# Will this change to a Trainium2 kernel pass its check?

The kernel runs 3 model parts in a row (stable3, qwenmoe, mobilellm) on the 8 cores of one Trainium2 chip. It is written with Tile and Bass and kept as a source tree under src/, which a build step joins into one file. The check builds it, runs it in the instruction-level simulator with the race detector on, and compares the outputs with a reference. The source before the change passes.

## The change

~~~diff
--- a/src/common/consts.py
+++ b/src/common/consts.py
@@ -1,34 +1,34 @@
 import numpy as np
-WIDTHS = {"ident": 128, "eighth": 96, "same32": 128, "ones": 128, "fold12": 32, "fold6": 128, "spread4": 128,
-          "lift": 128, "own6": 6, "rows18": 108}
+MAIN = {"ident": 128, "same32": 128, "lift": 128, "fold12": 32, "own6": 6}
+SMALL = {"fold6": 128, "rows18": 108, "spread4": 128}
+MADE = {"ones": 128, "eighth": 96}
 AT, WIDTH = {}, 0
-for _name, _w in WIDTHS.items():
-    AT[_name] = WIDTH
+for _name, _w in (MAIN | SMALL | MADE).items():
+    AT[_name] = (WIDTH, _w)
     WIDTH += _w
+MAIN_W, SMALL_W = sum(MAIN.values()), sum(SMALL.values())
 PLACE = 138
-def table():
-    p = np.arange(128)[:, None]
-    q = np.arange(128)[None, :]
-    t = {"ident": p == q}
-    t["eighth"] = (p == q) * 0.125
-    t["same32"] = (p % 32 == q % 32) & (p % 32 < 12)
-    t["ones"] = p >= 0 * q
-    t["fold12"] = (p // 48 * 6 + p % 6 == q) & (p < 96)
-    t["fold6"] = (p % 6 == q % 32) & (p < 48)
-    t["spread4"] = p == q // 32
+def tables():
+    p, q = np.arange(128)[:, None], np.arange(128)[None, :]
     up = (p // 64 == q // 64) & (p % 64 == q % 64 - 32)
     down = (p // 64 == q // 64) & (p % 64 == q % 64 + 32)
-    t["lift"] = up * 1.0 - down * 1.0
-    t["own6"] = p // 18 == q
-    t["rows18"] = (p % 6 == q // 18) & (p < 48)
-    cols = [np.broadcast_to(t[n], (128, 128))[:, :w] for n, w in WIDTHS.items()]
-    c = np.arange(PLACE)[None, :]
-    r = p % 32
-    for n in range(4):
-        cols.append((p // 32 == n) & (r < 12) & (c == 42 + r // 6 * 48 + r % 6))
-    return np.ascontiguousarray(np.concatenate(cols, axis=1).astype(np.float32))
+    t = {
+        "ident": p == q,
+        "same32": (p % 32 == q % 32) & (p % 32 < 12),
+        "lift": up * 1.0 - down * 1.0,
+        "fold12": (p // 48 * 6 + p % 6 == q) & (p < 96),
+        "own6": p // 18 == q,
+        "fold6": p % 6 == q % 32,
+        "rows18": p % 6 == q // 18,
+        "spread4": p == q // 32,
+    }
+    main = np.concatenate([t[n][:, :w] for n, w in MAIN.items()], axis=1)
+    small = np.concatenate([t[n][:48, :w] for n, w in SMALL.items()], axis=1)
+    r, c = np.arange(12)[:, None], np.arange(PLACE)[None, :]
+    place = c == 42 + r // 6 * 48 + r % 6
+    return [np.ascontiguousarray(a.astype(np.float32)) for a in (main, small, place)]
 def embed(kit):
-    kit.table = kit.nc.inline_tensor(table(), name="table")
-    kit.c32 = {n: kit.mem["tab32"][:, a:a + WIDTHS[n]] for n, a in AT.items()}
-    kit.c16 = {n: kit.mem["tab16"][:, a:a + WIDTHS[n]] for n, a in AT.items()}
+    kit.tables = [kit.nc.inline_tensor(t, name=f"table{i}") for i, t in enumerate(tables())]
+    kit.c32 = {n: kit.mem["tab32"][:, a:a + w] for n, (a, w) in AT.items()}
+    kit.c16 = {n: kit.mem["tab16"][:, a:a + w] for n, (a, w) in AT.items()}
 
--- a/src/common/vectors.py
+++ b/src/common/vectors.py
@@ -1,4 +1,4 @@
-from src.common.consts import WIDTH
+from src.common.consts import MAIN_W, SMALL_W
 from src.common.kit import ALU, ds
 from src.common.lines import section
 SPREAD, TURN, GATES = 0, 1, 2
@@ -6,6 +6,7 @@
     nc, ins, mem, small = kit.nc, kit.ins, kit.mem, kit.lines["small"]
     rows = mem["rows"]
     for dst, src in (
+        (mem["tab32"][:48, MAIN_W:MAIN_W + SMALL_W], kit.tables[1][:, :]),
         (rows[0:4, 0:512], ins["qwenmoe_g_m"].rearrange("(n f) -> n f", n=4)),
         (rows[0:1, 512:656], ins["mobilellm_g_a"].rearrange("(o f) -> o f", o=1)),
         (rows[0:1, 656:800], ins["mobilellm_g_m"].rearrange("(o f) -> o f", o=1)),
@@ -14,9 +15,15 @@
         (mem["gates_in"][:], ins["qwenmoe_gates"][:, :]),
     ):
         small.inc(nc.scalar.dma_start(out=dst, in_=src), 16)
+def made(kit):
+    nc, mem, pool = kit.nc, kit.mem, kit.lines["pool"]
+    nc.gpsimd.memset(kit.c32["ones"], 1.0)
+    nc.gpsimd.memset(kit.c16["ones"], 1.0)
+    pool.wait(nc.gpsimd, pool.inc(nc.gpsimd.memset(mem["place32"][:], 0.0)))
     core = nc.gpsimd.partition_id()
-    placed = kit.table[:, WIDTH:].rearrange("p (n c) -> p n c", n=4)[:, :, ds(42 - core * 6, 96)]
-    kit.lines["place"].inc(nc.gpsimd.dma_start(out=mem["place32"][:], in_=placed), 16)
+    for n in range(4):
+        op = nc.gpsimd.dma_start(out=mem["place32"][32 * n:32 * n + 12, n, :], in_=kit.tables[2][:, ds(42 - core * 6, 96)])
+        kit.lines["place"].inc(op, 16)
 def spread(kit):
     nc, mem, lines = kit.nc, kit.mem, kit.lines
     pe, act, dve, pool = (lines[n] for n in ("pe", "act", "dve", "pool"))
@@ -50,7 +57,7 @@
         dve.inc(nc.vector.tensor_tensor(out=mem["turn"][:], in0=parts[:, 0], in1=parts[:, 1], op=ALU.add))
         pe.wait(nc.scalar, third)
         act.inc(nc.scalar.copy(out=mem["gates"][:].rearrange("p e t -> p (e t)"), in_=bank[GATES][:, 0:288]))
-        lines["place"].wait(nc.scalar, 16)
+        lines["place"].wait(nc.scalar, lines["place"].total)
         act.inc(nc.scalar.copy(out=mem["place"][:], in_=mem["place32"][:]))
         for line in (act, dve):
             for name in ("rows", "gates_in", "gain2", "turn", "turn_parts", "ga", "gm", "gates", "place", "place32", "tab16", "tab32"):
--- a/src/stable3/layer.py
+++ b/src/stable3/layer.py
@@ -1,20 +1,21 @@
 from src.common import vectors
-from src.common.consts import WIDTH
+from src.common.consts import MAIN_W
 from src.common.lines import section
 from src.stable3 import down, gate_up, norm
 def run(kit, upto):
     nc, mem, lines = kit.nc, kit.mem, kit.lines
     with section(kit, "stable3") as sec:
         kit.x_ready = lines["xin"].inc(nc.sync.dma_start(out=mem["x_all"][:], in_=kit.ins["stable3_x"][:, :]), 16)
-        lines["tab"].inc(nc.sync.dma_start(out=mem["tab32"][:], in_=kit.table[:, 0:WIDTH]), 16)
+        lines["tab"].inc(nc.sync.dma_start(out=mem["tab32"][:, 0:MAIN_W], in_=kit.tables[0][:, :]), 16)
         for i, name in enumerate(("stable3_g_m", "stable3_b_m")):
             src = kit.ins[name].rearrange("(c f) -> c f", c=5)
             lines["vin"].inc(nc.scalar.dma_start(out=mem["vec_in"][5 * i:5 * i + 5, :], in_=src), 16)
         pool = lines["pool"]
         pool.wait(nc.gpsimd, pool.inc(nc.gpsimd.memset(mem["minus_half"][:], -0.5)))
         kit.stream.issue("st_down3")
+        vectors.load(kit)
         std = norm.stats(kit)
-        vectors.load(kit)
+        vectors.made(kit)
         for name in ("out0", "out1", "out1b", "out2"):
             sec.ends(pool, pool.inc(nc.gpsimd.memset(mem[name][:], 0.0)), mem[name])
         vec = norm.gains(kit)
@@ -32,5 +33,5 @@
                 sec.ends(line, line.total, mem.bank[b])
         for name in ("rows", "gates_in"):
             sec.ends(lines["small"], lines["small"].total, mem[name])
-        sec.ends(lines["place"], 16, mem["place32"])
+        sec.ends(lines["place"], lines["place"].total, mem["place32"])
 
--- a/src/stable3/norm.py
+++ b/src/stable3/norm.py
@@ -1,3 +1,4 @@
+from src.common.consts import MAIN_W, SMALL_W
 from src.common.flip import flip
 from src.common.kit import ACT, ALU
 from src.common.rms import inv_root
@@ -7,13 +8,19 @@
     pe, act, dve = kit.lines["pe"], kit.lines["act"], kit.lines["dve"]
     kit.lines["tab"].wait(nc.scalar, 16)
     kit.lines["vin"].wait(nc.tensor, 32)
-    act.wait(nc.tensor, act.inc(nc.scalar.copy(out=mem["tab16"][:], in_=mem["tab32"][:])))
+    act.inc(nc.scalar.copy(out=mem["tab16"][:, 0:MAIN_W], in_=mem["tab32"][:, 0:MAIN_W]))
+    made = act.inc(nc.scalar.mul(kit.c16["eighth"], kit.c32["ident"][:, 0:96], 0.125))
+    act.wait(nc.tensor, made)
     op, ps = flip(kit, VEC, [mem["vec_in"][:, j:512:J] for j in range(J)], 10)
     pe.wait(nc.scalar, pe.inc(op))
     for v in range(2):
         src = ps[:, 0:40].rearrange("p (j v c) -> p v c j", j=J, v=2)[:, v]
         op = nc.scalar.copy(out=mem["vec1f"][:, v, :].rearrange("p (c j) -> p c j", j=J), in_=src)
-    return act.inc(op)
+    ready = act.inc(op)
+    kit.lines["small"].wait(nc.scalar, kit.lines["small"].total)
+    small = slice(MAIN_W, MAIN_W + SMALL_W)
+    act.inc(nc.scalar.copy(out=mem["tab16"][:48, small], in_=mem["tab32"][:48, small]))
+    return ready
 def stats(kit):
     nc, dve = kit.nc, kit.lines["dve"]
     x, st = kit.mem["x_all"], kit.mem["stat"]
~~~

## Review

The diff splits the constant table: SMALL columns fill 48 rows only, MADE columns are made by engines, and eighth is written in c16 alone. Starting from the names c16, c32, tab16 and tab32 in its hunks: which lines of src/ read or write these tables, and with which row ranges?

~~~text
$ grep -rnE 'c16|c32|tab16|tab32|place32|kit\.table|WIDTH' src
src/qwenmoe/layer.py:22:        ends(sec, shown, *(mem[t] for t in ("ht2", "silu2", "tmp2", "hid2", "gates", "part2", "place", "y0", "gain2", "tab16")), *mem.bank)
src/qwenmoe/head.py:16:            mm = fold(kit, mem.bank[b], kit.c16["fold12"][:96, :], parts, 256)
src/qwenmoe/head.py:22:        summed = pe.inc(nc.tensor.matmul(mem.bank[SUM][:, 0:1], lhsT=kit.c32["same32"], rhs=st[:, 40:41], start=True, stop=True))
src/qwenmoe/head.py:35:        ends(sec, shown, *(mem[t] for t in ("got1", "sq2", "stat", "y0", "h2", "h2t", "tab16", "tab32", "gain2", "minus_half")),
src/stable3/down.py:7:        along(kit, [mem.bank[b][:96, :]], kit.c16["eighth"][:96, 0:96], [mem["x_all"][:, 512 * n:512 * n + 512]], True, False)
src/stable3/norm.py:10:    act.wait(nc.tensor, act.inc(nc.scalar.copy(out=mem["tab16"][:], in_=mem["tab32"][:])))
src/stable3/layer.py:2:from src.common.consts import WIDTH
src/stable3/layer.py:9:        lines["tab"].inc(nc.sync.dma_start(out=mem["tab32"][:], in_=kit.table[:, 0:WIDTH]), 16)
src/stable3/layer.py:29:            for name in ("x_all", "stat", "z1", "ht1", "silu1", "hid1", "part1", "tab16", "tab32", "vec_in", "vec1f", "minus_half"):
src/stable3/layer.py:35:        sec.ends(lines["place"], 16, mem["place32"])
src/stable3/rest.py:17:        along(kit, [ps], kit.c16["eighth"][:96, 0:96], [mem["x_all"][:, MAIN:]], True, False)
src/stable3/rest.py:23:        ends(sec, shown, mem["x_all"], mem["hid1"], mem["tab16"], mem["gain2"], mem["part_o"], mem.bank[0], mem.bank[BANK])
src/mobilellm/queries.py:9:    gq, qk, sel = mem["gq"], mem["qk"], kit.c16["fold6"][:48, 0:32]
src/mobilellm/queries.py:15:    nc.tensor.matmul(mem.bank[SS][:32, 0:1], lhsT=kit.c32["fold6"][:48, 0:32], rhs=squares, start=True, stop=True)
src/mobilellm/queries.py:16:    summed = pe.inc(nc.tensor.matmul(mem.bank[SS][:108, 1:2], lhsT=kit.c32["rows18"][:48, :], rhs=squares, start=True, stop=True))
src/mobilellm/mlp.py:13:    total = pe.inc(nc.tensor.matmul(mem.bank[SUM][:48, 0:1], lhsT=mem["ss_all"][:], rhs=kit.c32["ones"][:8, 0:1], start=True, stop=True))
src/mobilellm/mlp.py:17:    return dve.inc(nc.vector.tensor_scalar(out=mem["rdiag"][:], in0=kit.c32["ident"][:48, 0:48], scalar1=st[:48, 51:52], scalar2=None, op0=ALU.mult))
src/mobilellm/mlp.py:29:            spread = kit.lines["pe"].inc(nc.tensor.matmul(mem.bank[SCALE][:, 0:48], lhsT=kit.c32["ones"][:48, :], rhs=mem["rdiag"][:],
src/mobilellm/mlp.py:59:        names = ("h4a", "h4b", "ss_all", "stat", "minus_half", "rdiag", "r4", "gate4", "up4", "silu4", "hid4", "part4", "gain2", "tab16", "tab32")
src/mobilellm/project.py:13:                                  rhs=kit.c16["ident"][:48, 0:48], start=r == 0, stop=r == 7)
src/mobilellm/project.py:34:                mms = along(kit, [mem.bank[SQ][:48, 0:1]], mem["sq3"][:rows, i, :], [kit.c32["ones"][:rows, 0:1]], i == 0, i == 1)
src/mobilellm/project.py:56:        ends(sec, shown, *(mem[t] for t in ("gotf", "xt", "xg", "sq3", "pq", "ga", "gain2", "tab16", "tab32")),
src/mobilellm/finish.py:8:            nc.tensor.matmul(mem.bank[SUM][:48, first:first + rows], lhsT=mem["x2"][:rows, i, :], rhs=kit.c32["ident"][:rows, 0:rows],
src/mobilellm/finish.py:11:            mm = nc.tensor.matmul(mem.bank[SUM][:48, 0:144], lhsT=kit.c16["ident"][:48, 0:48], rhs=mem["got4"][:, r, :], start=False, stop=r == 7,
src/mobilellm/finish.py:15:        for name in ("got4", "x2", "y2", "tab16", "tab32"):
src/mobilellm/attend.py:40:        names = ("gq", "stat", "qk", "v_new", "qt", "turn", "sparse", "kt", "p", "pb", "pt", "dg", "pn", "mt", "gain2", "tab16", "tab32", "minus_half")
src/mobilellm/softmax.py:31:    diag = dve.inc(nc.vector.tensor_scalar(out=mem["dg"][:], in0=kit.c16["ident"][:108, 0:108], scalar1=p[:, NEW:NEW + 1], scalar2=st[:108, 52:53],
src/mobilellm/softmax.py:40:    spread = pe.inc(nc.tensor.matmul(mem.bank[PN][:SEQ, 0:108], lhsT=kit.c16["own6"][:108, :], rhs=mem["dg"][:], start=True, stop=True))
src/mobilellm/out.py:31:            mm = nc.tensor.matmul(mem.bank[SUM][0:1, 0:48], lhsT=kit.c32["ones"][:rows, 0:1], rhs=sq[:rows, i, :], start=i == 0, stop=i == 1)
src/mobilellm/out.py:34:        for name in ("mt_all", "xt", "x2", "pay", "sq4", "gm", "ss_row", "tab32"):
src/mobilellm/keys.py:20:                                                 kit.c16["ident"][:96, 0:96], tile_position=(0, 64 * g))
src/mobilellm/keys.py:30:        ends(sec, shown, mem["kt"], mem["tab16"], *(mem.bank[b] for b in KEY_FLIP))
src/common/flip.py:8:        op = kit.nc.tensor.transpose(ps[:cols, at:at + width], view, kit.c16["ident"][:rows, 0:width])
src/common/warm.py:3:        kit.nc.tensor.matmul(kit.mem.bank[bank][:], lhsT=kit.c16["ident"], rhs=kit.mem["gain2"][:], start=True, stop=True)
src/common/outputs.py:8:        mm = fold(kit, ps, kit.c16["fold12"][:96, :], [mem[got][:, first + width * n:first + width * n + width] for n in range(blocks)], width)
src/common/outputs.py:10:        ends(sec, shown, mem[name], mem[got], mem["tab16"], ps)
src/common/arena.py:2:from src.common.consts import WIDTH
src/common/arena.py:5:    "tab32": ([128, WIDTH], F32), "tab16": ([128, WIDTH], BF16), "place": ([128, 4, 96], BF16), "minus_half": ([128, 12], F32),
src/common/arena.py:27:        "place32": (4480, [128, 4, 96], F32),
src/common/consts.py:2:WIDTHS = {"ident": 128, "eighth": 96, "same32": 128, "ones": 128, "fold12": 32, "fold6": 128, "spread4": 128,
(59 lines in all)
~~~

The grep lists readers of the tables: SMALL names are sliced to 48 rows in queries.py, eighth is read as c16 in down.py and rest.py, and place32 sits at arena.py:27. The lines printed, 40 of 59, include none of src/common/vectors.py, so its reads do not show. How does src/common/vectors.py, changed by the diff, read the tables and what does it wait for?

~~~text
$ cat -n src/common/vectors.py | sed -n '1,62p'
1	from src.common.consts import WIDTH
2	from src.common.kit import ALU, ds
3	from src.common.lines import section
4	SPREAD, TURN, GATES = 0, 1, 2
5	def load(kit):
6	    nc, ins, mem, small = kit.nc, kit.ins, kit.mem, kit.lines["small"]
7	    rows = mem["rows"]
8	    for dst, src in (
9	        (rows[0:4, 0:512], ins["qwenmoe_g_m"].rearrange("(n f) -> n f", n=4)),
10	        (rows[0:1, 512:656], ins["mobilellm_g_a"].rearrange("(o f) -> o f", o=1)),
11	        (rows[0:1, 656:800], ins["mobilellm_g_m"].rearrange("(o f) -> o f", o=1)),
12	        (rows[0:1, 800:832], ins["mobilellm_cos"][:, :]),
13	        (rows[0:1, 832:864], ins["mobilellm_sin"][:, :]),
14	        (mem["gates_in"][:], ins["qwenmoe_gates"][:, :]),
15	    ):
16	        small.inc(nc.scalar.dma_start(out=dst, in_=src), 16)
17	    core = nc.gpsimd.partition_id()
18	    placed = kit.table[:, WIDTH:].rearrange("p (n c) -> p n c", n=4)[:, :, ds(42 - core * 6, 96)]
19	    kit.lines["place"].inc(nc.gpsimd.dma_start(out=mem["place32"][:], in_=placed), 16)
20	def spread(kit):
21	    nc, mem, lines = kit.nc, kit.mem, kit.lines
22	    pe, act, dve, pool = (lines[n] for n in ("pe", "act", "dve", "pool"))
23	    rows, c16, c32, bank = mem["rows"], kit.c16, kit.c32, mem.bank
24	    with section(kit, "vectors") as sec:
25	        lines["small"].wait(nc.tensor, lines["small"].total)
26	        first = pe.inc(nc.tensor.matmul(bank[SPREAD][:], lhsT=c16["spread4"][:4, :], rhs=rows[0:4, 0:512], start=True, stop=True))
27	        one = c16["ident"][0:1, 0:1]
28	        for v in range(2):
29	            for i, (at, n) in enumerate(((0, 128), (128, 16))):
30	                at += 512 + 144 * v
31	                nc.tensor.matmul(bank[TURN][:n, 64 + 2 * v + i:65 + 2 * v + i], lhsT=rows[0:1, at:at + n], rhs=one, start=True, stop=True)
32	        second = pe.inc(nc.tensor.matmul(bank[TURN][:, 0:64], lhsT=c16["ones"][0:1, :], rhs=rows[0:1, 800:864], start=True, stop=True))
33	        for e in range(3):
34	            mm = nc.tensor.matmul(bank[GATES][:, 96 * e:96 * e + 96], lhsT=mem["gates_in"][:, e:e + 1].broadcast_to([96, 128]),
35	                                  rhs=c16["ident"][:96, 0:96], start=True, stop=True)
36	        third = pe.inc(mm)
37	        pe.wait(nc.scalar, first)
38	        act.inc(nc.scalar.copy(out=mem["gain2"][:], in_=bank[SPREAD][:]))
39	        pe.wait(nc.vector, second)
40	        parts = mem["turn_parts"]
41	        for k, name in enumerate(("ident", "lift")):
42	            angle = bank[TURN][:, 32 * k:32 * k + 32].rearrange("p (o f) -> p o f", o=1).broadcast_to([128, 4, 32])
43	            made = nc.vector.tensor_tensor(out=parts[:, k].rearrange("p (n f) -> p n f", n=4), in0=c32[name].rearrange("p (n f) -> p n f", n=4),
44	                                           in1=angle, op=ALU.mult)
45	        made = dve.inc(made)
46	        for v, name in enumerate(("ga", "gm")):
47	            for i, n in enumerate((128, 16)):
48	                nc.vector.tensor_copy(out=mem[name][:n, i:i + 1], in_=bank[TURN][:n, 64 + 2 * v + i:65 + 2 * v + i])
49	        dve.wait(nc.vector, made)
50	        dve.inc(nc.vector.tensor_tensor(out=mem["turn"][:], in0=parts[:, 0], in1=parts[:, 1], op=ALU.add))
51	        pe.wait(nc.scalar, third)
52	        act.inc(nc.scalar.copy(out=mem["gates"][:].rearrange("p e t -> p (e t)"), in_=bank[GATES][:, 0:288]))
53	        lines["place"].wait(nc.scalar, 16)
54	        act.inc(nc.scalar.copy(out=mem["place"][:], in_=mem["place32"][:]))
55	        for line in (act, dve):
56	            for name in ("rows", "gates_in", "gain2", "turn", "turn_parts", "ga", "gm", "gates", "place", "place32", "tab16", "tab32"):
57	                sec.ends(line, line.total, mem[name])
58	            for b in (SPREAD, TURN, GATES):
59	                sec.ends(line, line.total, bank[b])
~~~

Lines 25-32 show spread making nc.tensor wait on small before reading c16 spread4, ident and ones; the diff fills spread4 by a scalar copy and ones by gpsimd memsets. Hazard one: those reads may lack a wait on act or pool. From the layer.py hunk: where does spread run against norm and pool, and what ends place32?

~~~text
$ cat -n src/stable3/layer.py | sed -n '1,36p'
1	from src.common import vectors
2	from src.common.consts import WIDTH
3	from src.common.lines import section
4	from src.stable3 import down, gate_up, norm
5	def run(kit, upto):
6	    nc, mem, lines = kit.nc, kit.mem, kit.lines
7	    with section(kit, "stable3") as sec:
8	        kit.x_ready = lines["xin"].inc(nc.sync.dma_start(out=mem["x_all"][:], in_=kit.ins["stable3_x"][:, :]), 16)
9	        lines["tab"].inc(nc.sync.dma_start(out=mem["tab32"][:], in_=kit.table[:, 0:WIDTH]), 16)
10	        for i, name in enumerate(("stable3_g_m", "stable3_b_m")):
11	            src = kit.ins[name].rearrange("(c f) -> c f", c=5)
12	            lines["vin"].inc(nc.scalar.dma_start(out=mem["vec_in"][5 * i:5 * i + 5, :], in_=src), 16)
13	        pool = lines["pool"]
14	        pool.wait(nc.gpsimd, pool.inc(nc.gpsimd.memset(mem["minus_half"][:], -0.5)))
15	        kit.stream.issue("st_down3")
16	        std = norm.stats(kit)
17	        vectors.load(kit)
18	        for name in ("out0", "out1", "out1b", "out2"):
19	            sec.ends(pool, pool.inc(nc.gpsimd.memset(mem[name][:], 0.0)), mem[name])
20	        vec = norm.gains(kit)
21	        ready = norm.features(kit, std, vec)
22	        up_done = gate_up.matmuls(kit, ready)
23	        down.seed(kit)
24	        hid = gate_up.hidden(kit, up_done)
25	        done = down.matmuls(kit, hid)
26	        down.store(kit, done)
27	        kit.stream.issue(upto)
28	        for line in (lines["act"], lines["dve"]):
29	            for name in ("x_all", "stat", "z1", "ht1", "silu1", "hid1", "part1", "tab16", "tab32", "vec_in", "vec1f", "minus_half"):
30	                sec.ends(line, line.total, mem[name])
31	            for b in range(8):
32	                sec.ends(line, line.total, mem.bank[b])
33	        for name in ("rows", "gates_in"):
34	            sec.ends(lines["small"], lines["small"].total, mem[name])
35	        sec.ends(lines["place"], 16, mem["place32"])
~~~

Lines 16-24 run stats, load, the out memsets, gains, features, matmuls, seed and hidden in stable3, but no line shows spread being called; the old line 35 ended place32 at 16. Line 20 shows gains before features, so the vector and table waits sit in src/stable3/norm.py. What does norm.py make PE wait for after gains?

~~~text
$ cat -n src/stable3/norm.py | sed -n '1,62p'
1	from src.common.flip import flip
2	from src.common.kit import ACT, ALU
3	from src.common.rms import inv_root
4	from src.stable3.config import CHUNKS, FLIP, J, VEC
5	def gains(kit):
6	    nc, mem = kit.nc, kit.mem
7	    pe, act, dve = kit.lines["pe"], kit.lines["act"], kit.lines["dve"]
8	    kit.lines["tab"].wait(nc.scalar, 16)
9	    kit.lines["vin"].wait(nc.tensor, 32)
10	    act.wait(nc.tensor, act.inc(nc.scalar.copy(out=mem["tab16"][:], in_=mem["tab32"][:])))
11	    op, ps = flip(kit, VEC, [mem["vec_in"][:, j:512:J] for j in range(J)], 10)
12	    pe.wait(nc.scalar, pe.inc(op))
13	    for v in range(2):
14	        src = ps[:, 0:40].rearrange("p (j v c) -> p v c j", j=J, v=2)[:, v]
15	        op = nc.scalar.copy(out=mem["vec1f"][:, v, :].rearrange("p (c j) -> p c j", j=J), in_=src)
16	    return act.inc(op)
17	def stats(kit):
18	    nc, dve = kit.nc, kit.lines["dve"]
19	    x, st = kit.mem["x_all"], kit.mem["stat"]
20	    kit.lines["xin"].wait(nc.vector, kit.x_ready)
21	    for c in range(CHUNKS):
22	        last = nc.vector.bn_stats(out=st[:96, 2 + 6 * c:8 + 6 * c], in_=x[:, 512 * c:512 * c + 512])
23	    dve.wait(nc.vector, dve.inc(last))
24	    done = dve.inc(nc.vector.bn_aggr(out=st[:96, 32:34], in_=st[:96, 2:32]))
25	    dve.wait(nc.vector, done)
26	    nc.vector.tensor_scalar(out=st[:96, 0:1], in0=st[:96, 32:33], scalar1=0.0, scalar2=None, op0=ALU.add)
27	    return inv_root(kit, st[:96, 1:2], st[:96, 33:34], st[:96, 34:35], 1)
28	def features(kit, std, vec_ready):
29	    nc, mem = kit.nc, kit.mem
30	    pe, dve, act = kit.lines["pe"], kit.lines["dve"], kit.lines["act"]
31	    x, z, st, ht, vec = mem["x_all"], mem["z1"], mem["stat"], mem["ht1"], mem["vec1f"]
32	    ready = []
33	    kit.lines["pool"].wait(nc.vector, std)
34	    zs = [dve.inc(nc.vector.tensor_scalar(out=z[:, 512 * c:512 * c + 512], in0=x[:, 512 * c:512 * c + 512], scalar1=st[:96, 0:1],
35	                                          scalar2=st[:96, 1:2], op0=ALU.subtract, op1=ALU.mult)) for c in range(CHUNKS)]
36	    for c in range(CHUNKS):
37	        dve.wait(nc.tensor, zs[c])
38	        if c == 4:
39	            ready[0][0].wait(nc.tensor, ready[0][1])
40	        op, ps = flip(kit, FLIP[c % 4], [z[:, 512 * c + j:512 * c + 512:J] for j in range(J)], 96)
41	        flipped = pe.inc(op)
42	        eng, line = ((nc.vector, dve), (nc.scalar, act))[c % 2]
43	        pe.wait(eng, flipped)
44	        if c < 2:
45	            act.wait(eng, vec_ready)
46	        for j in range(J):
47	            k = J * c + j
48	            src = ps[:, 96 * j:96 * j + 96]
49	            if line is dve:
50	                op = nc.vector.tensor_scalar(out=ht[:, k, :], in0=src, scalar1=vec[:, 0, k:k + 1], scalar2=vec[:, 1, k:k + 1],
51	                                             op0=ALU.mult, op1=ALU.add)
52	            else:
53	                op = nc.scalar.activation(out=ht[:, k, :], in_=src, func=ACT.Identity, scale=vec[:, 0, k:k + 1], bias=vec[:, 1, k:k + 1])
54	        ready.append((line, line.inc(op)))
55	    return ready
~~~

Norm.py lines 10 and 37-45 show PE waiting on the table copy, then on dve for z; the act counts of features go into the ready list returned at line 55. The small copy returns no count to PE. From lines.py, imported in the layer.py hunk: what do inc, wait, total and section do, and may a count stand for earlier work?

~~~text
$ cat -n src/common/lines.py | sed -n '1,60p'
1	from contextlib import contextmanager
2	class Line:
3	    def __init__(self, tc, name):
4	        self.sem = tc.alloc_semaphore(name)
5	        self.name = name
6	        self.total = 0
7	        self.entry = 0
8	    def inc(self, inst, n=1):
9	        inst.then_inc(self.sem, n)
10	        self.total += n
11	        return self.total
12	    def wait(self, engine, count):
13	        engine.wait_ge(self.sem, max(0, count - self.entry))
14	class Section:
15	    def __init__(self):
16	        self.done = {}
17	    def ends(self, line, count, *tensors):
18	        self.done.setdefault((line.sem, count - line.entry), []).extend(t[:] for t in tensors)
19	@contextmanager
20	def section(kit, name):
21	    for line in kit.lines.values():
22	        line.entry = line.total
23	    kit.stream.begin()
24	    sec = Section()
25	    with kit.tc.tile_critical(name=name, done=sec.done):
26	        yield sec
27	        kit.stream.ends(sec)
28	        for line in kit.lines.values():
29	            if line.total > line.entry:
30	                sec.done.setdefault((line.sem, line.total - line.entry), [])
~~~

Lines.py 12-13 and 22 subtract the entry total, so the small wait at the head of spread becomes zero and later sections rest on the done lists; layer.py 28-30 ends tab16 and tab32 on act and dve without pool. Hazard two: gpsimd memsets of ones go unlisted. Which lines use gpsimd or pool, or call spread, rest or section?

~~~text
$ grep -rnE 'gpsimd|pool|spread\(|with section|\.issue\(|rest\.|tile_critical' src
src/qwenmoe/layer.py:8:    with section(kit, "qwenmoe") as sec:
src/qwenmoe/layer.py:10:            sec.ends(lines["pool"], lines["pool"].inc(nc.gpsimd.memset(mem[name][:], 0.0)), mem[name])
src/qwenmoe/layer.py:11:        kit.stream.issue(upto)
src/qwenmoe/layer.py:25:    with section(kit, f"qw_rest{some[0]}") as sec:
src/qwenmoe/head.py:10:    pe, act, dve, pool = (lines[n] for n in ("pe", "act", "dve", "pool"))
src/qwenmoe/head.py:12:    with section(kit, "qw_head") as sec:
src/qwenmoe/head.py:25:        pool.wait(nc.vector, rstd)
src/stable3/norm.py:33:    kit.lines["pool"].wait(nc.vector, std)
src/stable3/layer.py:7:    with section(kit, "stable3") as sec:
src/stable3/layer.py:13:        pool = lines["pool"]
src/stable3/layer.py:14:        pool.wait(nc.gpsimd, pool.inc(nc.gpsimd.memset(mem["minus_half"][:], -0.5)))
src/stable3/layer.py:15:        kit.stream.issue("st_down3")
src/stable3/layer.py:19:            sec.ends(pool, pool.inc(nc.gpsimd.memset(mem[name][:], 0.0)), mem[name])
src/stable3/layer.py:27:        kit.stream.issue(upto)
src/stable3/rest.py:14:    with section(kit, "st_rest") as sec:
src/mobilellm/queries.py:44:    nc, mem, st, pool = kit.nc, kit.mem, kit.mem["stat"], kit.lines["pool"]
src/mobilellm/queries.py:45:    pool.wait(nc.vector, rooted)
src/mobilellm/queries.py:47:    pool.wait(nc.scalar, rooted)
src/mobilellm/mlp.py:12:    pe, dve, pool = (kit.lines[n] for n in ("pe", "dve", "pool"))
src/mobilellm/mlp.py:16:    pool.wait(nc.vector, rooted)
src/mobilellm/mlp.py:53:    with section(kit, "mo_mlp") as sec:
src/mobilellm/project.py:47:    with section(kit, "mo_project") as sec:
src/mobilellm/project.py:49:        stream.issue(upto, hold=(kit.lines["pe"], folded))
src/mobilellm/finish.py:6:    with section(kit, "mo_finish") as sec:
src/mobilellm/attend.py:33:    with section(kit, "mo_attend") as sec:
src/mobilellm/out.py:10:    with section(kit, "mo_out") as sec:
src/mobilellm/out.py:17:                    stream.issue(upto, hold=(pe, pe.inc(mm)))
src/mobilellm/keys.py:7:    with section(kit, "mo_keys") as sec:
src/schedule.py:20:            + stable3_rest.loads(ins) + mobilellm_config.loads_project(ins) + mobilellm_config.loads_past(ins, "k") + b[:1]
src/schedule.py:25:    kit.lines = {name: Line(tc, name) for name in ("xin", "tab", "vin", "small", "place", "pe", "act", "dve", "pool")}
src/schedule.py:36:    vectors.spread(kit)
src/schedule.py:41:    stable3_rest.run(kit)
src/common/outputs.py:6:    with section(kit, f"rows_{name}") as sec:
src/common/lines.py:25:    with kit.tc.tile_critical(name=name, done=sec.done):
src/common/rms.py:3:    nc, dve, pool = kit.nc, kit.lines["dve"], kit.lines["pool"]
src/common/rms.py:6:    dve.wait(nc.gpsimd, var)
src/common/rms.py:7:    return pool.inc(nc.gpsimd.tensor_tensor(out=out, in0=scratch, in1=kit.mem["minus_half"][:rows, 0:1], op=ALU.pow))
src/common/vectors.py:17:    core = nc.gpsimd.partition_id()
src/common/vectors.py:19:    kit.lines["place"].inc(nc.gpsimd.dma_start(out=mem["place32"][:], in_=placed), 16)
src/common/vectors.py:20:def spread(kit):
(42 lines in all)
~~~

The grep shows spread called at schedule.py:36 and in stable3, besides Pool's own wait at layer.py:14, no pool wait but norm.py:33 on std, so no line printed for that section hands the ones memsets to PE. Place32 is ended on place, whose DMAs follow the pool wait. In lib/concourse: where is tile_critical, with its done list, defined?

~~~text
$ grep -rnE 'tile_critical|done_sem|critical_done|done=|CriticalSection|class .*Critical' lib/concourse
(library or docs, not printed)
~~~

The grep pointed to lib/concourse/tile_rust.pyi line 849 for the definition of tile_critical. Whether PE in spread waits for the pool memset of ones or the place DMAs decides hazard two. From that definition: which engines wait at entry for a section's tensors?

~~~text
$ cat -n lib/concourse/tile_rust.pyi | sed -n '847,926p'
(library or docs, not printed)
~~~

Of tile_critical those lines gave only the signature, with its done argument, so which engines wait at entry stays open. The docs folder may state the rule. From that name, in docs: what is said of done, and of the engines that wait when a later section touches a tensor that is named?

~~~text
$ grep -rnE 'done=|done list|`done`|critical' docs
(library or docs, not printed)
~~~

The docs grep answers in part: where more than one key lists a tile, every one of these values has to be reached before the tile counts as done with, and each value is relative to the entry of its section; it pointed to docs/trainium-docs/programming-models/02-tile.md lines 118-160. From there: does each engine wait for the listed tiles that its own body uses, and what becomes of a write whose count is not listed with its tile?

~~~text
$ cat -n docs/trainium-docs/programming-models/02-tile.md | sed -n '116,172p'
(library or docs, not printed)
~~~

Line 153 of the page says that, with done=, code behind a section waits for the value listed with a tile when it depends on what the body did with that tile; line 168 leaves it to the kernel to list values at which its tiles are finished. Layer.py 28-30 lists tab16 on act and dve, so the pool memset of ones is uncovered unless PE learns of it otherwise. From schedule.py:36: what runs between stable3 and spread, and what is the stream?

~~~text
$ cat -n src/schedule.py | sed -n '1,60p'
1	from concourse.engine_type import EngineType
2	from src.common import consts, outputs, vectors
3	from src.common.arena import Arena
4	from src.common.exchange import Exchange, mine_pieces, row_pieces
5	from src.common.kit import Kit
6	from src.common.lines import Line
7	from src.common.stream import Stream
8	from src.mobilellm import attend, finish, keys, mlp, out, project
9	from src.mobilellm import config as mobilellm_config
10	from src.mobilellm.config import MINE
11	from src.qwenmoe import config as qwenmoe_config
12	from src.qwenmoe import head
13	from src.qwenmoe import layer as qwenmoe
14	from src.stable3 import config as stable3_config
15	from src.stable3 import layer as stable3
16	from src.stable3 import rest as stable3_rest
17	def loads(ins):
18	    b = qwenmoe_config.loads_down(ins, "b", qwenmoe_config.B)
19	    return (stable3_config.loads(ins) + qwenmoe_config.loads_in(ins) + qwenmoe_config.loads_down(ins, "a", qwenmoe_config.A)
20	            + stable3_rest.loads(ins) + mobilellm_config.loads_project(ins) + mobilellm_config.loads_past(ins, "k") + b[:1]
21	            + mobilellm_config.loads_past(ins, "v") + b[1:3] + mobilellm_config.loads_out(ins) + b[3:] + mobilellm_config.loads_mlp(ins))
22	def run(tc, ins, outs):
23	    kit = Kit(tc, ins, outs)
24	    mem = kit.mem = Arena(kit.nc)
25	    kit.lines = {name: Line(tc, name) for name in ("xin", "tab", "vin", "small", "place", "pe", "act", "dve", "pool")}
26	    with mem.stack, tc.manual_schedule(engines={EngineType.Pool, EngineType.SP}), Exchange(kit) as x:
27	        kit.stream = Stream(kit, loads(ins))
28	        consts.embed(kit)
29	        first_layer(kit, mem, x)
30	        second_layer(kit, mem, x)
31	        third_layer(kit, mem, x)
32	def first_layer(kit, mem, x):
33	    stable3.run(kit, "qw_up31")
34	    x.at("y0 parts").rows_to_owners((mem["got1"], mem["part1"], 0, 2048))
35	def second_layer(kit, mem, x):
36	    vectors.spread(kit)
37	    head.run(kit)
38	    x.at("h2").slots_to_all(mem["ht2"], mem["h2t"])
39	    qwenmoe.run(kit, "qw_down_b0")
40	    x.at("y1 parts").features_to_owners(mem["gotf"], mem["part2"], MINE, hold=True)
41	    stable3_rest.run(kit)
42	    x.at("row parts").rows_to_owners((mem["got2"], mem["part2"], 0, 1152), (mem["got_o"], mem["part_o"], 0, 512))
43	def third_layer(kit, mem, x):
44	    nc, outs = kit.nc, kit.outs
45	    project.run(kit, "mo_up")
46	    x.at("qkv parts").sequences_to_owners(mem["gq"], mem["pq"])
47	    keys.run(kit)
48	    qwenmoe.rest(kit, (0,))
49	    attend.run(kit)
50	    x.at("mix").slots_to_all(mem["mt_all"], mem["mt"])
51	    qwenmoe.rest(kit, (1, 2))
52	    outputs.rows(kit, "y1a", "got2", 0, 3, 384, 1)
53	    outputs.rows(kit, "y0r", "got_o", 0, 1, 512, 7)
54	    out.run(kit, "mo_down")
55	    x.at("h4").mine_to_all(mem["h4a"], mem["h4b"], mem["pay"], mem["ss_row"], mem["ss_all"])
56	    qwenmoe.rest(kit, (3,))
57	    mlp.run(kit)
58	    x.at("rest parts").rows_to_owners((mem["got2"], mem["part2"], 1152, 2048))
59	    x.at("rows").to_rank0(row_pieces(mem["out0"], mem["y0"], 4, 512) + row_pieces(mem["out0"], mem["y0r"], 1, 512, 2048)
60	                          + row_pieces(mem["out1"], mem["y1a"], 3, 384))
~~~

Schedule.py 32-36 puts only an exchange call on got1 and part1 between stable3 and spread; line 7 imports Stream from src/common/stream.py without showing its engine. The ones hazard may close if a stream load that PE awaits is issued by Pool after the memset. From that import: which engine issues loads, and what do begin and ends add?

~~~text
$ cat -n src/common/stream.py | sed -n '1,70p'
1	from dataclasses import dataclass, field
2	from src.common.arena import RING, size_of
3	from src.common.kit import BF16
4	from src.common.lines import Line
5	SEMS = 16
6	@dataclass
7	class Load:
8	    name: str
9	    shape: list
10	    pieces: object
11	    tensor: object = None
12	    ready: int = 0
13	    line: object = None
14	    after: int = -1
15	    dmas: list = field(default_factory=list)
16	class Stream:
17	    def __init__(self, kit, loads):
18	        self.kit, self.loads, self.issued, self.released = kit, loads, 0, 0
19	        self.by_name = {ld.name: ld for ld in loads}
20	        self.lines = [Line(kit.tc, f"load{i}") for i in range(SEMS)]
21	        for line in self.lines:
22	            kit.lines[line.name] = line
23	        self.freed = kit.lines["freed"] = Line(kit.tc, "freed")
24	        self.plan()
25	    def plan(self):
26	        at, spans, counts = 0, [], [0] * SEMS
27	        for i, ld in enumerate(self.loads):
28	            n = size_of(ld.shape, BF16)
29	            if at + n > RING:
30	                at = 0
31	            ld.tensor = self.kit.mem.put(f"w{i}", ld.shape, BF16, self.kit.mem.ring_at + at)
32	            ld.after = max([i - SEMS] + [k for k, (a, b) in enumerate(spans) if a < at + n and at < b])
33	            spans.append((at, at + n))
34	            at += n
35	            ld.line, ld.dmas = self.lines[i % SEMS], ld.pieces(ld.tensor)
36	            counts[i % SEMS] += 16 * len(ld.dmas)
37	            ld.ready = counts[i % SEMS]
38	        for i in range(1, len(self.loads)):
39	            self.loads[i].after = max(self.loads[i].after, self.loads[i - 1].after)
40	    def issue(self, upto, hold=None):
41	        sync = self.kit.nc.sync
42	        if hold:
43	            hold[0].wait(sync, hold[1])
44	        last = self.loads.index(self.by_name[upto])
45	        while self.issued <= last:
46	            ld = self.loads[self.issued]
47	            if ld.after >= 0:
48	                self.freed.wait(sync, ld.after + 1)
49	            for dst, src in ld.dmas:
50	                count = ld.line.inc(sync.dma_start(out=dst, in_=src), 16)
51	            assert count == ld.ready
52	            self.issued += 1
53	    def wait(self, engine, name):
54	        ld = self.by_name[name]
55	        ld.line.wait(engine, ld.ready)
56	        return ld.tensor
57	    def free(self, inst, name):
58	        assert self.loads[self.released].name == name, (name, self.loads[self.released].name)
59	        self.released += 1
60	        self.freed.inc(inst)
61	    def count_of(self, name):
62	        return self.loads.index(self.by_name[name]) + 1
63	    def begin(self):
64	        self.first = self.released, self.issued
65	    def ends(self, sec):
66	        for i in range(self.first[0], self.released):
67	            sec.ends(self.freed, i + 1, self.loads[i].tensor)
68	        for ld in self.loads[max(self.released, self.first[1]):self.issued]:
69	            sec.ends(ld.line, ld.ready, ld.tensor)
~~~

Stream.py lines 41-50 answer that loads are issued by nc.sync, and begin and ends add no wait on pool, so no load carries the ones memset to PE. The neighbours of place32 in arena.py and the exchange's internals were not read and stay open. Does the check report a data race between the gpsimd memset of tab16 ones and the PE read at vectors.py:32?

## Verdict

1. The change cuts the constant table into a sync DMA, a small DMA of 48 rows, gpsimd memsets for ones, a scalar mul for eighth and gpsimd DMAs for place32.
2. Before, one scalar copy wrote the whole of tab16; PE waited on it at norm.py:10, and layer.py:28-30 ended tab16 on act and dve.
3. Rows: queries.py reads fold6 and rows18 at [:48], vectors.py:26 reads spread4 at [:4]; nothing unwritten is read there.
4. spread4: the new scalar copy waits for small, and its act count lies below the act total that ends tab16 and tab32. Closed. Eighth: the PE wait on made covers it. Closed.
5. place32: memset, a pool wait, then DMAs on place; layer.py:35 becomes the total, 4 x 16 = 64. Closed for that order; its neighbours in arena.py were not read, so that stays open.
6. ones, the weightiest: vectors.py:32 has PE read c16 ones. With done=, the section page has code behind a section wait for the value listed with a tile when it depends on what the body did with that tile. Tab16 is listed on act and dve, not pool. In stable3, norm.py:33 waits for std, issued before the memsets; lines.py:29-30 adds no tensor under pool; vectors.py:25 waits on small; stream.py:41-50 issues from sync. No read line orders the memset before PE, so the detector likely reports a race on tab16.

Forecast: data race.

## The check

~~~text
tile_stack_stable3_qwenmoe_mobilellm.py: 37 modules, 1311 lines
E   concourse.bass_interp.WorkerRaceCondition: Worker process crashed during simulation: 1 (exit code 1), 2 (exit code 1), 3 (exit code 1), 4 (exit code 1), 5 (exit code 1), 6 (exit code 1), 7 (exit code 1), 8 (exit code 1)
E   Worker 1 raised bass_rust.RaceCondition: Single-core race (core 0)
E   READ(timed_kernel/tab16_95) without proper synchronization with prior op WRITE(timed_kernel/tab16_95) which is Pool instruction #9, but this READ is only synchronized with Pool instructions through #7.
E   Prior Instruction I-264 :  PL Memset out=[dt.bfloat16@timed_kernel/tab16_95_set+786:[[1010, 128], [1, 128]]] mode=Const constant=16256  layer=timed_kernel
E   Current Instruction I-794 :  PE Matmult out=[dt.float32@bank1_set:[[512, 128], [1, 64]]] in=[dt.bfloat16@timed_kernel/rows_101_set+800:[[864, 1], [1, 64]], dt.bfloat16@timed_kernel/tab16_95_set+786:[[1010, 1], [1, 128]]] start_tensor_calc=True stop_tensor_calc=True tile_size=(32, 128) tile_position=(0, 0)  update:S[pe]++1 layer=timed_kernel
E   Prior WRITE AP: PhysicalAccessPattern(ap=[[1010, 128], [1, 128]], offset=786, dtype=dt.bfloat16, dynamic_ap_info=None, memref='timed_kernel/tab16_95', memsetref='timed_kernel/tab16_95_set', shape_register=None, bass_ap=None)
E   Current READ AP: PhysicalAccessPattern(ap=[[1010, 1], [1, 128]], offset=786, dtype=dt.bfloat16, dynamic_ap_info=None, memref='timed_kernel/tab16_95', memsetref='timed_kernel/tab16_95_set', shape_register=None, bass_ap=None)
E   Shadow view of prior WRITE:54
E   Shadow view of current READ:539
E   Prior Instruction Traceback:
E     File "test_sim_stack_stable3_qwenmoe_mobilellm.py", line 1161, in test_tile_stack_stable3_qwenmoe_mobilellm
E       _rtest()
E     File "test_sim_stack_stable3_qwenmoe_mobilellm.py", line 867, in test_tile_stack_stable3_qwenmoe_mobilellm
E       _ret = tile_stack_stable3_qwenmoe_mobilellm_kernel(tc, ins, outs)
E     File "src/main.py:6, in tile_stack_stable3_qwenmoe_mobilellm_kernel
E       schedule__run(tc, ins, outs)
E     File "src/schedule.py:29, in schedule__run
E       schedule__first_layer(kit, mem, x)
E     File "src/schedule.py:33, in schedule__first_layer
E       stable3_layer__run(kit, "qw_up31")
E     File "src/stable3/layer.py:18, in stable3_layer__run
E       common_vectors__made(kit)
E     File "src/common/vectors.py:21, in common_vectors__made
E       nc.gpsimd.memset(kit.c16["ones"], 1.0)
E   Current Instruction Traceback:
E     File "test_sim_stack_stable3_qwenmoe_mobilellm.py", line 1161, in test_tile_stack_stable3_qwenmoe_mobilellm
E       _rtest()
E     File "test_sim_stack_stable3_qwenmoe_mobilellm.py", line 867, in test_tile_stack_stable3_qwenmoe_mobilellm
E       _ret = tile_stack_stable3_qwenmoe_mobilellm_kernel(tc, ins, outs)
E     File "src/main.py:6, in tile_stack_stable3_qwenmoe_mobilellm_kernel
E       schedule__run(tc, ins, outs)
E     File "src/schedule.py:30, in schedule__run
E       schedule__second_layer(kit, mem, x)
E     File "src/schedule.py:36, in schedule__second_layer
E       common_vectors__spread(kit)
E     File "src/common/vectors.py:39, in common_vectors__spread
E       second = pe.inc(nc.tensor.matmul(bank[common_vectors__TURN][:, 0:64], lhsT=c16["ones"][0:1, :], rhs=rows[0:1, 800:864], start=True, stop=True))
E   caused by RuntimeError: in instruction I-794: OpDebugInfo(OpDebugInfoData { op_name: None, tensorizer_id: None, filename: Some("tile_stack_stable3_qwenmoe_mobilellm.py"), lineno: Some(427), bass_funcname: Some("common_vectors__spread"), kernel_name: Some("test_tile_stack_stable3_qwenmoe_mobilellm:timed_kernel"), 
E   (The other workers' errors are in this exception's `raised`, and on stderr.)
1 failed
~~~

## Finding the cause

The check answers yes: PE I-794 in spread reads tab16 at offset 786 while Pool instruction 9, the c16 ones memset in made, is unordered, PE being synchronized through 7. The place32 neighbours stayed open. From arena.py:27: which other tensors share place32's bytes, now memset by Pool, and are tab16 and tab32 placed apart?

~~~text
$ cat -n src/common/arena.py | sed -n '1,75p'
1	from contextlib import ExitStack
2	from src.common.consts import WIDTH
3	from src.common.kit import BF16, F32
4	FIXED = {
5	    "tab32": ([128, WIDTH], F32), "tab16": ([128, WIDTH], BF16), "place": ([128, 4, 96], BF16), "minus_half": ([128, 12], F32),
6	    "stat": ([128, 64], F32), "x_all": ([96, 2560], BF16), "vec_in": ([10, 512], BF16), "rows": ([4, 864], BF16), "gates_in": ([96, 3], BF16), "vec1f": ([128, 2, 20], F32),
7	    "hid1": ([128, 7, 96], BF16), "y0": ([128, 512], BF16), "gain2": ([128, 512], BF16), "gates": ([128, 3, 96], F32),
8	    "hid2": ([128, 12, 96], BF16), "part2": ([96, 2048], BF16), "part_o": ([96, 512], BF16),
9	    "got2": ([96, 2048], BF16), "got_o": ([96, 512], BF16), "y1a": ([96, 384], BF16), "y1b": ([64, 448], BF16), "y0r": ([32, 512], BF16),
10	    "xt": ([128, 2, 48], BF16), "xg": ([128, 2, 48], BF16), "sq3": ([128, 2, 48], F32), "ga": ([128, 2], F32), "turn": ([128, 128], BF16),
11	    "gm": ([128, 2], F32), "qk": ([128, 384], BF16), "v_new": ([32, 384], BF16), "qt": ([128, 3, 4, 6], BF16),
12	    "p": ([108, 193], F32), "pb": ([108, 193], BF16), "pt": ([96, 2, 108], BF16), "dg": ([108, 108], BF16), "pn": ([6, 108], BF16),
13	    "mt": ([128, 9, 6], BF16), "mt_all": ([128, 8, 54], BF16), "x2": ([128, 2, 48], F32), "sq4": ([128, 2, 48], F32), "pay": ([128, 2, 48], BF16),
14	    "ss_row": ([1, 48], F32), "ss_all": ([8, 48], F32), "h4a": ([128, 8, 48], BF16), "h4b": ([128, 48], BF16), "rdiag": ([48, 48], F32),
15	    "r4": ([128, 48], F32), "gate4": ([128, 144], F32), "up4": ([128, 144], F32), "silu4": ([128, 144], F32), "hid4": ([128, 3, 48], BF16),
16	    "part4": ([48, 1152], BF16), "got4": ([48, 8, 144], BF16), "y2": ([48, 144], BF16), "out2": ([48, 1152], BF16),
17	    "got1": ([96, 2048], BF16), "ht2": ([128, 8, 192], BF16), "gotf": ([48, 8, 144], BF16), "gq": ([48, 1922], BF16),
18	    "out0": ([96, 2560], BF16), "out1": ([96, 1152], BF16), "out1b": ([96, 896], BF16),
19	}
20	ZONES = {
21	    "low": {
22	        "z1": (0, [96, 2560], BF16), "ht1": (5120, [128, 20, 96], BF16), "silu1": (8960, [128, 672], F32), "part1": (11648, [96, 2048], BF16),
23	        "kt": (0, [128, 18, 194], BF16), "sparse": (7008, [128, 18 * 134], BF16), "pq": (11840, [48, 1922], BF16), 
24	    },
25	    "high": {
26	        "h2": (0, [128, 512], BF16), "h2t": (1024, [128, 16, 12], BF16), "turn_parts": (1408, [128, 2, 128], F32), "sq2": (2432, [128, 512], F32),
27	        "place32": (4480, [128, 4, 96], F32),
28	        "silu2": (0, [128, 2, 288], F32), "tmp2": (2304, [128, 288], F32),
29	    },
30	}
31	RING = 112 * 1024
32	def size_of(shape, dtype):
33	    n = 4 if dtype == F32 else 2
34	    for d in shape[1:]:
35	        n *= d
36	    return -(-n // 32) * 32
37	class Arena:
38	    def __init__(self, nc):
39	        self.nc, self.stack, self.t = nc, ExitStack(), {}
40	        self.start = -(-nc.sbuf_base // 32) * 32
41	        at = 0
42	        for name, (shape, dtype) in FIXED.items():
43	            self.put(name, shape, dtype, at)
44	            at += size_of(shape, dtype)
45	        for uses in ZONES.values():
46	            for name, (offset, shape, dtype) in uses.items():
47	                self.put(name, shape, dtype, at + offset)
48	            at += max(offset + size_of(shape, dtype) for offset, shape, dtype in uses.values())
49	        self.ring_at = at
50	        self.total = at + RING
51	        self.fence = self.stack.enter_context(nc.sbuf_tensor("arena", [128, self.total // 2], BF16))
52	        self.bank = [self.stack.enter_context(nc.psum_tensor(f"bank{i}", [128, 512], F32)) for i in range(8)]
53	    def put(self, name, shape, dtype, at):
54	        self.t[name] = self.nc.alloc_sbuf_tensor_at(name, shape, dtype, offset=self.start + at)
55	        return self.t[name]
56	    def __getitem__(self, name):
57	        return self.t[name]
~~~

From the failing traceback, which passes through src/stable3/layer.py:18: how do the memsets, the sec.ends lines and the pool count read in the changed file?

~~~text
$ cat -n src/stable3/layer.py | sed -n '1,37p'
1	from src.common import vectors
2	from src.common.consts import MAIN_W
3	from src.common.lines import section
4	from src.stable3 import down, gate_up, norm
5	def run(kit, upto):
6	    nc, mem, lines = kit.nc, kit.mem, kit.lines
7	    with section(kit, "stable3") as sec:
8	        kit.x_ready = lines["xin"].inc(nc.sync.dma_start(out=mem["x_all"][:], in_=kit.ins["stable3_x"][:, :]), 16)
9	        lines["tab"].inc(nc.sync.dma_start(out=mem["tab32"][:, 0:MAIN_W], in_=kit.tables[0][:, :]), 16)
10	        for i, name in enumerate(("stable3_g_m", "stable3_b_m")):
11	            src = kit.ins[name].rearrange("(c f) -> c f", c=5)
12	            lines["vin"].inc(nc.scalar.dma_start(out=mem["vec_in"][5 * i:5 * i + 5, :], in_=src), 16)
13	        pool = lines["pool"]
14	        pool.wait(nc.gpsimd, pool.inc(nc.gpsimd.memset(mem["minus_half"][:], -0.5)))
15	        kit.stream.issue("st_down3")
16	        vectors.load(kit)
17	        std = norm.stats(kit)
18	        vectors.made(kit)
19	        for name in ("out0", "out1", "out1b", "out2"):
20	            sec.ends(pool, pool.inc(nc.gpsimd.memset(mem[name][:], 0.0)), mem[name])
21	        vec = norm.gains(kit)
22	        ready = norm.features(kit, std, vec)
23	        up_done = gate_up.matmuls(kit, ready)
24	        down.seed(kit)
25	        hid = gate_up.hidden(kit, up_done)
26	        done = down.matmuls(kit, hid)
27	        down.store(kit, done)
28	        kit.stream.issue(upto)
29	        for line in (lines["act"], lines["dve"]):
30	            for name in ("x_all", "stat", "z1", "ht1", "silu1", "hid1", "part1", "tab16", "tab32", "vec_in", "vec1f", "minus_half"):
31	                sec.ends(line, line.total, mem[name])
32	            for b in range(8):
33	                sec.ends(line, line.total, mem.bank[b])
34	        for name in ("rows", "gates_in"):
35	            sec.ends(lines["small"], lines["small"].total, mem[name])
36	        sec.ends(lines["place"], lines["place"].total, mem["place32"])
~~~

Arena.py answers both: tab32 and tab16 head the fixed run, and place32 starts at 4480, where sq2 ends (2432 plus 512 x 4 = 2048), so no zone neighbour overlaps it. Layer.py 29-31 still names no pool count for the tables. Does a pool entry taken right after made order the PE read in spread?

The message names PE I-794, the matmul of spread at vectors.py:39, which reads c16 ones in tab16 at offset 786, and I-264, the Pool memset at vectors.py:21, as unordered: PE is synchronized with Pool through 7, the memset is 9. Layer.py:29-31 ends tab16 and tab32 on act and dve. When one scalar copy wrote all of tab16 those counts covered it. The change moved ones to gpsimd memsets in made, whose only increment of pool, on the place32 memset behind them, is named for neither table, so PE gets no wait at spread that covers them. The wait on std at norm.py covers Pool work before made. The place32 memset stands after both ones memsets on Pool, so its count covers them.

~~~diff
--- a/src/stable3/layer.py
+++ b/src/stable3/layer.py
@@ -16,6 +16,7 @@
         vectors.load(kit)
         std = norm.stats(kit)
         vectors.made(kit)
+        sec.ends(pool, pool.total, mem["tab16"], mem["tab32"])
         for name in ("out0", "out1", "out1b", "out2"):
             sec.ends(pool, pool.inc(nc.gpsimd.memset(mem[name][:], 0.0)), mem[name])
         vec = norm.gains(kit)
~~~

With tab16 and tab32 also ended at the pool count of the place32 memset, Tile likely adds a wait on pool before the PE matmul in spread and before the first later use of tab32. The race is likely gone, the build is likely accepted, and the outputs likely match the reference.

~~~text
tile_stack_stable3_qwenmoe_mobilellm.py: 37 modules, 1312 lines
Relative error of output 0 in the simulator: 3.066e-03
Relative error of output 1 in the simulator: 4.716e-03
Relative error of output 2 in the simulator: 6.289e-03
1 passed
~~~

## Why

In src/common/vectors.py, made fills the ones columns of tab16 by a gpsimd memset, and a PE matmul of spread reads them in a later section. The changed src/stable3/layer.py ended tab16 on act and dve but not on pool; the pool wait in norm.py is for std, taken before made. The check raised RaceCondition: PE's read was synchronized with Pool instructions through #7, and the memset was #9. With one line added, which ends tab16 and tab32 at the pool count taken right after made, the check passed. That line names both tables, so the runs do not isolate tab16's entry from tab32's.

In these runs tab16 held where each engine that wrote it in stable3 had a count covering its writes among the section's entries for tab16, and failed where Pool had none.

Read before the verdict: src/common/vectors.py:1-62, src/stable3/layer.py:1-36, src/stable3/norm.py:1-62, src/common/lines.py:1-60, lib/concourse/tile_rust.pyi:847-926, docs/trainium-docs/programming-models/02-tile.md:116-172, src/schedule.py:1-60, src/common/stream.py:1-70.
